# Will this change to a Trainium2 kernel pass its check?

The kernel runs 3 model parts in a row (granite350, mixerl, yuan) on the 8 cores of one Trainium2 chip. It is written with Tile and Bass and kept as a source tree under src/, which a build step joins into one file. The check builds it, runs it in the instruction-level simulator with the race detector on, and compares the outputs with a reference. The source before the change passes.

## The change

~~~diff
--- a/src/common/arena.py
+++ b/src/common/arena.py
@@ -12,7 +12,7 @@
     "g_y": ((8, 128), BF), "m_y": ((3, 128), BF), "part": ((3, 1024), BF), "parts": ((3, 8, 128), BF),
 }
 GRANITE_FRONT = {
-    "g_x": ((8, 1024), BF), "g_wqkv": ((8, 256), BF), "g_cs": ((8, 2, 32), BF),     "g_rstd": ((8,), F32), "g_junk": ((8, 128), BF), "g_xt": ((2, 8, 128), BF), "g_ss": ((8,), F32), "g_ssg0": ((8, 3), F32), "g_ssg1": ((8, 5), F32), "g_csr": ((2, 32), F32), "g_t1": ((3, 2, 32), F32), "g_t2": ((3, 2, 32), F32),
+    "g_x": ((8, 1024), BF), "g_wqkv": ((8, 256), BF), "g_cs": ((8, 2, 32), BF),     "g_rstd": ((8,), F32), "g_junk": ((8, 128), BF), "g_xt": ((2, 8, 128), BF), "g_ss": ((8,), F32), "g_ssg": ((8, 8), F32), "g_csr": ((2, 32), F32), "g_t1": ((3, 2, 32), F32), "g_t2": ((3, 2, 32), F32),
     "g_qk": ((2, 192), BF), "g_q": ((8, 2, 128), BF), "g_k": ((1024,), BF), "g_v": ((8, 66), BF), "g_nmx": ((2, 2), F32),
     "g_nm": ((2,), BF), "g_p": ((8, 2, 128), BF), "g_rs": ((2,), F32), "g_mixn": ((128,), BF),
 }
--- a/src/common/stream.py
+++ b/src/common/stream.py
@@ -1,8 +1,8 @@
-RING = 8
-def issue(k, n, load):
+RING, DEPTH = 16, 3
+def issue(k, n, load, depth=RING):
     ready, dst, src = load
-    if n >= RING:
-        k.nc.sync.wait_ge(k.ring[n % RING], 16 * (n // RING))
+    if n >= depth:
+        k.nc.sync.wait_ge(k.ring[(n - depth) % RING], 16 * ((n - depth) // RING + 1))
     if ready:
         k.nc.sync.wait_ge(*ready)
     k.nc.sync.dma_start(out=dst, in_=src).then_inc(k.ring[n % RING], 16)
--- a/src/granite350/plan.py
+++ b/src/granite350/plan.py
@@ -7,10 +7,10 @@
     "granite350_w_gate": (None, ALL), "granite350_w_up": (None, ALL), "granite350_w_down": (ALL, None), "granite350_g_m": (ALL,),
 }
 FIRST = 0
-LOAD = {"xs": 1, "rows": 2, "wqkv": 3, "cs": 9, "wo": 15, "wgu": 18, "wd": 22}
-X = [0, 6, 8, 16, 17, 20, 21, 23]
-ROWS_OF_OTHERS = [7, 11, 12, 13, 14]
-STATS = [(0, 3), (3, 8)]
+LOAD = {"wqkv": 1, "rows": 4, "cs": 5, "xs": 7, "wo": 15, "wgu": 18, "wd": 22}
+X = [0, 8, 9, 16, 17, 20, 21, 23]
+ROWS_OF_OTHERS = range(10, 15)
+STATS = [(0, 1), (1, 3), (3, 8)]
 OUT = [(0, 3), (3, 8)]
 COUNT = 24
 def loads(k):
@@ -23,9 +23,9 @@
         src = k.ins[name].rearrange("(c p) -> c p", p=P)
         return m.rows[ROWS[to] : ROWS[to] + src.shape[0], :], src
     cs = [(m.g_cs[:, :, i], rows(n)) for i, n in enumerate(("cos", "sin"))]
-    out = [x[0], (m.g_xs[:], rows("x")[:, :, bass.ds(core * P, P)]), row("g_a", "granite350_g_a")]
-    out += [(m.g_wqkv[:, :, 0:128], rows("w_q")), (m.g_wqkv[:, :, 128:192], rows("w_k")), (m.g_wqkv[:, :, 192:256], rows("w_v"))]
-    out += [x[1], row("g_m", "granite350_g_m"), x[2], *cs, row("b_tu", "mixerl_b_tu0"), row("b_td", "mixerl_b_td0"), row("b_up", "mixerl_b_c0up"), row("y_g", "yuan_g_m")]
+    out = [x[0], (m.g_wqkv[:, :, 0:128], rows("w_q")), (m.g_wqkv[:, :, 128:192], rows("w_k")), (m.g_wqkv[:, :, 192:256], rows("w_v"))]
+    out += [row("g_a", "granite350_g_a"), *cs, (m.g_xs[:], rows("x")[:, :, bass.ds(core * P, P)]), x[1], x[2]]
+    out += [row("g_m", "granite350_g_m"), row("b_tu", "mixerl_b_tu0"), row("b_td", "mixerl_b_td0"), row("b_up", "mixerl_b_c0up"), row("y_g", "yuan_g_m")]
     out += [(m.g_wo[:], rows("w_o")), x[3], x[4], (m.g_wgu[:, :, 0:256], rows("w_gate")), (m.g_wgu[:, :, 256:512], rows("w_up"))]
     out += [x[5], x[6], (m.g_wd[:], rows("w_down")), x[7]]
     assert len(out) == COUNT
--- a/src/granite350/scales.py
+++ b/src/granite350/scales.py
@@ -2,22 +2,29 @@
 from src.common.isa import F
 from src.common.stream import RING
 from src.granite350.config import EPS
-from src.granite350.plan import LOAD, STATS
+from src.granite350.plan import LOAD, STATS, X as LOADS_X
 def squares(k, g, at, left):
     nc, m = k.nc, k.t
     pe, act, dve, pool = at
-    n, (a, b) = LOAD["xs"], STATS[g]
+    n, (a, b) = (LOADS_X[0] if g == 0 else LOAD["xs"]), STATS[g]
     nc.scalar.wait_ge(k.ring[n % RING], 16 * (n // RING + 1))
+    if g == 0:
+        nc.scalar.activation(out=m.g_junk[:].rearrange("p t n -> p (t n)"), in_=m.g_x[:, 0], func=F.Square, scale=2.0**-5, accum_out=m.g_ss[:, 0:1]).then_inc(k.act, 1)
+        left["squares"] = (k.act, act + 1)
+        return pe, act + 1, dve, pool
+    nc.scalar.wait_ge(*left["squares"])
     for t in range(a, b):
         nc.scalar.activation(out=m.g_junk[:, t], in_=m.g_xs[:, t], func=F.Square, scale=2.0**-5, accum_out=m.g_ss[:, t : t + 1]).then_inc(k.act, 1)
     nc.gpsimd.wait_ge(k.act, act + b - a)
-    to = (m.g_ssg0, m.g_ssg1)[g]
-    exchange.gather(k, to[:], m.g_ss[:, a:b], k.ss_in[g])
+    exchange.gather(k, m.g_ssg[:, :, a:b], m.g_ss[:, a:b], k.ss_in[g - 1])
     return pe, act + b - a, dve, pool
 def scales(k, g, at, left):
     m, (a, b) = k.t, STATS[g]
-    sums = (m.g_ssg0, m.g_ssg1)[g][:].rearrange("p r t -> p t r")
-    at = rms.scale(k, at, sums, m.g_rstd[:, a:b], EPS, (k.ss_in[g], exchange.PIECE))
+    if g == 0:
+        k.nc.vector.wait_ge(*left["squares"])
+        at = rms.inverse_root(k, at, m.g_ss[:, 0:1], m.g_rstd[:, 0:1], EPS)
+    else:
+        at = rms.scale(k, at, m.g_ssg[:, :, a:b].rearrange("p r t -> p t r"), m.g_rstd[:, a:b], EPS, (k.ss_in[g - 1], exchange.PIECE))
     for t in range(a, b):
         left["rstd", t] = (k.pool, at[3])
     return at
--- a/src/mixerl/channels.py
+++ b/src/mixerl/channels.py
@@ -29,9 +29,9 @@
 def up(k, j, at, left):
     nc, m = k.nc, k.t
     pe, act, dve, pool = at
-    n = LOAD["wup"]
     b = k.banks[HIDDEN[j]][:, 0 : TILES * P]
-    nc.tensor.wait_ge(k.ring[n % RING], 16 * (n // RING + 1))
+    for n in range(LOAD["wup"], LOAD["wup"] + 8 if j == 0 else LOAD["wup"]):
+        nc.tensor.wait_ge(k.ring[n % RING], 16 * (n // RING + 1))
     nc.tensor.wait_ge(k.h2_in, exchange.PIECE)
     nc.tensor.wait_ge(*left["bank", HIDDEN[j]])
     group.product(nc, b, [(m.m_wup[:, r, j * P : j * P + P], m.m_h2g[:, r]) for r in range(8)]).then_inc(k.pe, 1)
@@ -43,8 +43,8 @@
     nc, m = k.nc, k.t
     pe, act, dve, pool = at
     banks = (MIXED_UP, HIDDEN[0:2], HIDDEN[2:4])[i]
-    n = LOAD["wdn"]
-    nc.tensor.wait_ge(k.ring[n % RING], 16 * (n // RING + 1))
+    for n in range(LOAD["wdn"], LOAD["wdn"] + 8 if i == 0 else LOAD["wdn"]):
+        nc.tensor.wait_ge(k.ring[n % RING], 16 * (n // RING + 1))
     for half, b in enumerate(banks):
         nc.tensor.wait_ge(*left["bank", b])
         for j in range(4):
--- a/src/mixerl/plan.py
+++ b/src/mixerl/plan.py
@@ -4,14 +4,18 @@
 SPEC = {f"mixerl_{n}": (ALL,) for n in ("g_t0", "b_t0", "g_c0", "b_c0", "b_c0up", "b_c0down")}
 SPEC |= {"mixerl_w_c0up": (None, ALL), "mixerl_w_c0down": (ALL, None)}
 FIRST = before.FIRST + before.COUNT
-LOAD = {"vec": FIRST, "wtu": FIRST + 5, "wtd": FIRST + 6, "wup": FIRST + 7, "wdn": FIRST + 8}
-COUNT = 9
+LOAD = {"vec": FIRST, "wtu": FIRST + 5, "wtd": FIRST + 8, "wup": FIRST + 10, "wdn": FIRST + 18}
+COUNT = 26
 def loads(k):
     m = k.t
     g = {n[len("mixerl_") :]: v for n, v in k.ins.items() if n.startswith("mixerl_")}
     rows = lambda name: g[name].rearrange("(c p) n -> p c n", p=P)
     out = [(m.m_row[0:1, i], g[n].rearrange("(o n) -> o n", o=1)) for i, n in enumerate(("g_t0", "b_t0", "g_c0", "b_c0", "b_c0down"))]
-    out += [(m.m_wtu[:], rows("w_tu0")), (m.m_wtd[:], rows("w_td0")), (m.m_wup[:], rows("w_c0up")), (m.m_wdn[:], rows("w_c0down"))]
+    for to, name, at_once in ((m.m_wtu, "w_tu0", 1), (m.m_wtd, "w_td0", 2), (m.m_wup, "w_c0up", 1)):
+        blocks = to.shape[1]
+        out += [(to[:, c : c + at_once], rows(name)[:, c : c + at_once]) for c in range(0, blocks, at_once)]
+    for c in range(4):
+        out += [(m.m_wdn[:, c, a : a + 512], rows("w_c0down")[:, c, a : a + 512]) for a in (0, 512)]
     assert len(out) == COUNT
     return out
 
--- a/src/mixerl/tokens.py
+++ b/src/mixerl/tokens.py
@@ -7,8 +7,8 @@
 def up(k, at, left):
     nc, m = k.nc, k.t
     pe, act, dve, pool = at
-    n = LOAD["wtu"]
-    nc.tensor.wait_ge(k.ring[n % RING], 16 * (n // RING + 1))
+    for n in range(LOAD["wtu"], LOAD["wtu"] + 3):
+        nc.tensor.wait_ge(k.ring[n % RING], 16 * (n // RING + 1))
     for i in range(TILES):
         nc.tensor.wait_ge(*left["h", 0, i])
         for j, b in enumerate(HIDDEN):
@@ -26,9 +26,9 @@
 def down(k, i, at, left):
     nc, m = k.nc, k.t
     pe, act, dve, pool = at
-    n = LOAD["wtd"]
     bank = MIXED_UP[i % 2]
-    nc.tensor.wait_ge(k.ring[n % RING], 16 * (n // RING + 1))
+    for n in (LOAD["wtd"], LOAD["wtd"] + 1):
+        nc.tensor.wait_ge(k.ring[n % RING], 16 * (n // RING + 1))
     nc.tensor.wait_ge(*left["u"])
     nc.tensor.wait_ge(*left["bank", bank])
     b = k.banks[bank][:, 0:P]
--- a/src/order.py
+++ b/src/order.py
@@ -1,6 +1,6 @@
 ORDER = [
-    ("consts",), ("turn", 0), ("prepare",), ("squares", 0), ("scales", 0), ("turn", 1), ("project", 0), ("others",), ("squares", 1), ("project", 1),
-    ("split", 0), ("peak", 0, 0), ("split", 1), ("turn", 2), ("scales", 1), ("row", 0), ("turn", 3), ("peak", 1, 0), ("project", 2), ("weights", 0),
+    ("consts",), ("turn", 0), ("prepare",), ("squares", 0), ("squares", 1), ("scales", 0), ("scales", 1), ("turn", 1), ("project", 0), ("others",), ("squares", 2), ("project", 1),
+    ("split", 0), ("peak", 0, 0), ("split", 1), ("turn", 2), ("scales", 2), ("row", 0), ("turn", 3), ("peak", 1, 0), ("project", 2), ("weights", 0),
     ("norm", 0), ("row", 1), ("split", 2), ("project", 3), ("mix", 0), ("peak", 2, 0), ("send", 0), ("weights", 1), ("norm", 1), ("split", 3),
     ("peak", 2, 1), ("turn", 4), ("mix", 1), ("turn", 5), ("send", 1), ("row", 2), ("resid", 0), ("project", 4), ("rturn", 0), ("peak", 3, 0),
     ("weights", 2), ("norm", 2), ("peak", 3, 1), ("resid", 1), ("project", 5), ("row", 3), ("rturn", 1), ("mix", 2), ("split", 4), ("gate", 0),
--- a/src/schedule.py
+++ b/src/schedule.py
@@ -12,16 +12,13 @@
     "mhand": mixer_finish.hand_over, "msend": mixer_finish.send,
     "fold": fold.fold, "yscale": gate.scales, "ygate": gate.gate, "yhid": gate.hidden, "yturn": gate.turn, "ydn": down.down, "yadd": down.add,
 }
-GAP = 3
 def run(k):
+    for n, load in enumerate(granite_plan.loads(k)):
+        stream.issue(k, n, (None, *load))
+    for n, load in enumerate([(None, *load) for load in mixer_plan.loads(k)] + yuan_plan.loads(k), mixer_plan.FIRST):
+        stream.issue(k, n, load, stream.DEPTH)
     left = {("bank", b): (k.pe, 0) for b in range(8)}
     at = (0, 0, 0, 0)
-    for n, load in enumerate(granite_plan.loads(k), granite_plan.FIRST):
-        stream.issue(k, n, (None, *load))
-    later = [(None, *load) for load in mixer_plan.loads(k)] + yuan_plan.loads(k)
-    for i, (what, *args) in enumerate(order.ORDER):
+    for what, *args in order.ORDER:
         at = STEPS[what](k, *args, at, left)
-        if i % GAP == 0 and i // GAP < len(later):
-            k.nc.sync.wait_ge(k.pe, at[0])
-            stream.issue(k, mixer_plan.FIRST + i // GAP, later[i // GAP])
 
--- a/src/yuan/down.py
+++ b/src/yuan/down.py
@@ -7,7 +7,7 @@
     nc, m = k.nc, k.t
     pe, act, dve, pool = at
     banks = (4 * i + 1, 4 * i + 2) if h == 0 else (4 * i + 3, 4 * i)
-    for n in range(LOAD["wd"], LOAD["wd"] + 6):
+    for n in range(LOAD["wd"], LOAD["wd"] + 24 if (i, h) == (0, 0) else LOAD["wd"]):
         nc.tensor.wait_ge(k.ring[n % RING], 16 * (n // RING + 1))
     nc.tensor.wait_ge(*left["y turned", i])
     for q, b in enumerate(banks):
--- a/src/yuan/plan.py
+++ b/src/yuan/plan.py
@@ -5,7 +5,7 @@
 SPEC = {"yuan_w_gate": (None, ALL), "yuan_w_up": (None, ALL), "yuan_w_down": (ALL, None)}
 FIRST = before.FIRST + before.COUNT
 LOAD = {"w": FIRST, "wd": FIRST + 32}
-COUNT = 38
+COUNT = 56
 def loads(k):
     m = k.t
     out = []
@@ -14,7 +14,8 @@
             for i, n in enumerate(("yuan_w_gate", "yuan_w_up")):
                 ready = (k.fold, 2 * c - 3 + i) if half and c > 1 else None
                 out.append((ready, to[:, i * HIDDEN : i * HIDDEN + HIDDEN], k.ins[n][row : row + P]))
-    out += [(None, m.y_wd[0:n, j], k.ins["yuan_w_down"][a : a + n]) for j, (a, n) in enumerate(BLOCKS)]
+    for j, (a, n) in enumerate(BLOCKS):
+        out += [(None, m.y_wd[0:n, j, b : b + 512], k.ins["yuan_w_down"][a : a + n, b : b + 512]) for b in range(0, 2048, 512)]
     assert len(out) == COUNT
     return out
 
~~~

## Review

The change replaces ring waits, splits loads and enlarges the ring to 16 semaphores. This look is to find which files and lines use RING, k.ring, DEPTH or GAP over the whole of src.

~~~text
$ grep -rnE 'RING|\.ring|DEPTH|GAP|LOAD\[' src
src/schedule.py:15:GAP = 3
src/schedule.py:24:        if i % GAP == 0 and i // GAP < len(later):
src/schedule.py:26:            stream.issue(k, mixer_plan.FIRST + i // GAP, later[i // GAP])
src/common/kit.py:3:from src.common.stream import RING
src/common/kit.py:8:    k.ring = [nc.alloc_semaphore(f"load{i}") for i in range(RING)]
src/common/stream.py:1:RING = 8
src/common/stream.py:4:    if n >= RING:
src/common/stream.py:5:        k.nc.sync.wait_ge(k.ring[n % RING], 16 * (n // RING))
src/common/stream.py:8:    k.nc.sync.dma_start(out=dst, in_=src).then_inc(k.ring[n % RING], 16)
src/granite350/output.py:4:from src.common.stream import RING
src/granite350/output.py:18:    n = LOAD["wo"]
src/granite350/output.py:19:    nc.tensor.wait_ge(k.ring[n % RING], 16 * (n // RING + 1))
src/granite350/output.py:23:    n = LOAD["xs"]
src/granite350/output.py:24:    nc.vector.wait_ge(k.ring[n % RING], 16 * (n // RING + 1))
src/granite350/front.py:4:from src.common.stream import RING
src/granite350/front.py:12:    nc.tensor.wait_ge(k.ring[n % RING], 16 * (n // RING + 1))
src/granite350/front.py:35:        for n in (LOAD["cs"], LOAD["cs"] + 1):
src/granite350/front.py:36:            nc.vector.wait_ge(k.ring[n % RING], 16 * (n // RING + 1))
src/granite350/ffn.py:4:from src.common.stream import RING
src/granite350/ffn.py:15:    for n in (LOAD["wgu"], LOAD["wgu"] + 1):
src/granite350/ffn.py:16:        nc.tensor.wait_ge(k.ring[n % RING], 16 * (n // RING + 1))
src/granite350/ffn.py:40:    n = LOAD["wd"]
src/granite350/ffn.py:41:    nc.tensor.wait_ge(k.ring[n % RING], 16 * (n // RING + 1))
src/granite350/prepare.py:4:from src.common.stream import RING
src/granite350/prepare.py:9:    n = LOAD["rows"]
src/granite350/prepare.py:10:    nc.tensor.wait_ge(k.ring[n % RING], 16 * (n // RING + 1))
src/granite350/prepare.py:13:    for n in range(LOAD["wqkv"], LOAD["wqkv"] + 3):
src/granite350/prepare.py:14:        nc.vector.wait_ge(k.ring[n % RING], 16 * (n // RING + 1))
src/granite350/prepare.py:23:        nc.tensor.wait_ge(k.ring[n % RING], 16 * (n // RING + 1))
src/granite350/scales.py:3:from src.common.stream import RING
src/granite350/scales.py:9:    n, (a, b) = LOAD["xs"], STATS[g]
src/granite350/scales.py:10:    nc.scalar.wait_ge(k.ring[n % RING], 16 * (n // RING + 1))
src/mixerl/tokens.py:4:from src.common.stream import RING
src/mixerl/tokens.py:10:    n = LOAD["wtu"]
src/mixerl/tokens.py:11:    nc.tensor.wait_ge(k.ring[n % RING], 16 * (n // RING + 1))
src/mixerl/tokens.py:29:    n = LOAD["wtd"]
src/mixerl/tokens.py:31:    nc.tensor.wait_ge(k.ring[n % RING], 16 * (n // RING + 1))
src/mixerl/channels.py:4:from src.common.stream import RING
src/mixerl/channels.py:32:    n = LOAD["wup"]
src/mixerl/channels.py:34:    nc.tensor.wait_ge(k.ring[n % RING], 16 * (n // RING + 1))
(52 lines in all)
~~~

The grep printed 40 of 52 lines; users include kit.py line 8, prepare.py, front.py, ffn.py and output.py. Loads 24 and 25 now wait only for loads 21 and 22, not 8 and 9. Which lines did the list cut in yuan?

~~~text
$ grep -rnE 'RING|\.ring|LOAD|nc\.sync|k\.fold|wait_ge\(k\.ring' src/yuan
src/yuan/down.py:3:from src.common.stream import RING
src/yuan/down.py:5:from src.yuan.plan import LOAD
src/yuan/down.py:10:    for n in range(LOAD["wd"], LOAD["wd"] + 6):
src/yuan/down.py:11:        nc.tensor.wait_ge(k.ring[n % RING], 16 * (n // RING + 1))
src/yuan/gate.py:15:    nc.tensor.wait_ge(k.fold, 16)
src/yuan/plan.py:7:LOAD = {"w": FIRST, "wd": FIRST + 32}
src/yuan/plan.py:15:                ready = (k.fold, 2 * c - 3 + i) if half and c > 1 else None
src/yuan/fold.py:3:from src.common.stream import RING
src/yuan/fold.py:5:from src.yuan.plan import LOAD
src/yuan/fold.py:12:        cols, n = slice(i * HIDDEN, i * HIDDEN + HIDDEN), LOAD["w"] + 4 * c + i
src/yuan/fold.py:13:        nc.scalar.wait_ge(k.ring[n % RING], 16 * (n // RING + 1))
src/yuan/fold.py:15:            nc.scalar.wait_ge(k.fold, 2 * c - 1 + i)
src/yuan/fold.py:18:        nc.vector.wait_ge(k.ring[n % RING], 16 * (n // RING + 1))
src/yuan/fold.py:20:        nc.vector.scalar_tensor_tensor(out=m.y_w[:, c, cols], in0=m.y_stage[:, c % 2, cols], scalar=columns.col(k, "y_g", 8 + c), in1=m.y_fold[:, i], op0=A.mult, op1=A.add).then_inc(k.fold, 1)
~~~

The ring order depends on how DMA completions are ordered and how the simulator models semaphore races. Which library lines mention semaphore races?

~~~text
$ grep -rnE '[Ss]emaphore race|semaphore_race|SemaphoreRace|sem.*race|race.*sem' lib/concourse
(library or docs, not printed)
~~~

Loads go through the sync engine. The stub race_detector.pyi names SemaphoreRace at line 42. Which documentation lines state how the race detector treats semaphores raised by several DMA copies in flight?

~~~text
$ grep -rnE '(in flight|outstanding|same semaphore|one semaphore|complet).*(semaphore|sem)|SemaphoreRace' docs
(library or docs, not printed)
~~~

The search in docs pointed to line 152 of the DMA engine page, which warns of two copies sharing one semaphore. What do the lines around it say about several copies in flight on one semaphore?

~~~text
$ cat -n docs/trainium-docs/engines/05-dma-engines.md | sed -n '146,180p'
(library or docs, not printed)
~~~

The stub's part after line 123 may define how waits and increments are checked. Which entries in lines 124 to 203 concern semaphores and queues?

~~~text
$ cat -n lib/concourse/race_detector.pyi | sed -n '124,203p'
(library or docs, not printed)
~~~

Which ring waits does prepare.py make for rows?

~~~text
$ cat -n src/granite350/prepare.py | sed -n '1,60p'
1	from src.common import columns
2	from src.common.arena import PEAKS
3	from src.common.isa import A
4	from src.common.stream import RING
5	from src.granite350.plan import LOAD, ROWS_OF_OTHERS
6	def fold(k, at, left):
7	    nc, m = k.nc, k.t
8	    nc.tensor.wait_ge(*left["ident"])
9	    n = LOAD["rows"]
10	    nc.tensor.wait_ge(k.ring[n % RING], 16 * (n // RING + 1))
11	    pe, act, dve, pool = columns.turn(k, 0, k.banks[PEAKS], at)
12	    left["bank", PEAKS] = (k.dve, dve)
13	    for n in range(LOAD["wqkv"], LOAD["wqkv"] + 3):
14	        nc.vector.wait_ge(k.ring[n % RING], 16 * (n // RING + 1))
15	    nc.vector.wait_ge(k.dve, dve)
16	    for c in range(8):
17	        nc.vector.tensor_scalar(out=m.g_wqkv[:, c], in0=m.g_wqkv[:, c], scalar1=columns.col(k, "g_a", c), scalar2=None, op0=A.mult).then_inc(k.dve, 1)
18	    left["w_qkv"] = (k.dve, dve + 8)
19	    return pe, act, dve + 8, pool
20	def others(k, at, left):
21	    nc = k.nc
22	    for n in ROWS_OF_OTHERS:
23	        nc.tensor.wait_ge(k.ring[n % RING], 16 * (n // RING + 1))
24	    nc.tensor.wait_ge(*left["bank", PEAKS])
25	    at = columns.turn(k, 1, k.banks[PEAKS], at)
26	    left["columns"] = left["bank", PEAKS] = (k.dve, at[2])
27	    return at
~~~

Loads 10 to 14 of the new order are rows of vectors. Which partition counts does ROWS give them, and where do g_ss, g_junk and g_x occur?

~~~text
$ grep -rnE 'ROWS|def inverse_root|def scale|def gather|g_ss|g_junk\b|g_x\b|g_x\[|g_rstd|"rstd"|"squares"|m_row\b' src
src/schedule.py:7:    "consts": consts.emit, "prepare": prepare.fold, "others": prepare.others, "squares": scales.squares, "scales": scales.scales, "turn": front.turn, "project": front.project, "split": front.split,
src/common/arena.py:8:MIXER_W = {"m_wtu": ((3, 512), BF), "m_wtd": ((4, 384), BF), "m_wup": ((8, 512), BF), "m_wdn": ((4, 1024), BF), "m_row": ((5, 128), BF), "m_vec": ((5, 128), BF)}
src/common/arena.py:15:    "g_x": ((8, 1024), BF), "g_wqkv": ((8, 256), BF), "g_cs": ((8, 2, 32), BF),     "g_rstd": ((8,), F32), "g_junk": ((8, 128), BF), "g_xt": ((2, 8, 128), BF), "g_ss": ((8,), F32), "g_ssg0": ((8, 3), F32), "g_ssg1": ((8, 5), F32), "g_csr": ((2, 32), F32), "g_t1": ((3, 2, 32), F32), "g_t2": ((3, 2
src/common/rms.py:2:def inverse_root(k, at, x, out, eps):
src/common/rms.py:9:def scale(k, at, sums, out, eps, landed):
src/common/columns.py:2:ROWS = {"g_a": 0, "g_m": 32, "b_tu": 33, "b_td": 37, "b_up": 40, "y_g": 44}
src/common/columns.py:15:    return k.t.cols[:, ROWS[name] + i : ROWS[name] + i + 1]
src/common/exchange.py:2:def gather(k, out, mine, landed, pattern="R p f -> S p R f", **sizes):
src/order.py:2:    ("consts",), ("turn", 0), ("prepare",), ("squares", 0), ("scales", 0), ("turn", 1), ("project", 0), ("others",), ("squares", 1), ("project", 1),
src/granite350/front.py:14:    group.turn(nc, b, [m.g_x[:, t, c * P : c * P + P] for c in range(8)], m.ident).then_inc(k.pe, 1)
src/granite350/front.py:29:    rstd = m.g_rstd[:, t : t + 1]
src/granite350/front.py:33:    nc.vector.wait_ge(*left["rstd", t])
src/granite350/plan.py:2:from src.common.columns import ROWS
src/granite350/plan.py:12:ROWS_OF_OTHERS = [7, 11, 12, 13, 14]
src/granite350/plan.py:21:    x = [(m.g_x[:, t], g["x"][t * P : t * P + P]) for t in range(8)]
src/granite350/plan.py:24:        return m.rows[ROWS[to] : ROWS[to] + src.shape[0], :], src
src/granite350/prepare.py:5:from src.granite350.plan import LOAD, ROWS_OF_OTHERS
src/granite350/prepare.py:22:    for n in ROWS_OF_OTHERS:
src/granite350/scales.py:12:        nc.scalar.activation(out=m.g_junk[:, t], in_=m.g_xs[:, t], func=F.Square, scale=2.0**-5, accum_out=m.g_ss[:, t : t + 1]).then_inc(k.act, 1)
src/granite350/scales.py:14:    to = (m.g_ssg0, m.g_ssg1)[g]
src/granite350/scales.py:15:    exchange.gather(k, to[:], m.g_ss[:, a:b], k.ss_in[g])
src/granite350/scales.py:17:def scales(k, g, at, left):
src/granite350/scales.py:19:    sums = (m.g_ssg0, m.g_ssg1)[g][:].rearrange("p r t -> p t r")
src/granite350/scales.py:20:    at = rms.scale(k, at, sums, m.g_rstd[:, a:b], EPS, (k.ss_in[g], exchange.PIECE))
src/granite350/scales.py:22:        left["rstd", t] = (k.pool, at[3])
src/mixerl/norm.py:29:def scale(k, n, at, left):
src/mixerl/plan.py:13:    out = [(m.m_row[0:1, i], g[n].rearrange("(o n) -> o n", o=1)) for i, n in enumerate(("g_t0", "b_t0", "g_c0", "b_c0", "b_c0down"))]
src/mixerl/prepare.py:10:    row, vec = (x[:].rearrange("p i n -> p (i n)") for x in (m.m_row, m.m_vec))
src/yuan/gate.py:5:def scales(k, i, at, left):
~~~

In channels.py and yuan/down.py the changed ring waits now stand under j == 0, i == 0 and (i, h) == (0, 0), so the order of steps matters. What is the order of steps, as given by every line of order.py?

~~~text
$ grep -rnE . src/order.py
1:ORDER = [
2:    ("consts",), ("turn", 0), ("prepare",), ("squares", 0), ("scales", 0), ("turn", 1), ("project", 0), ("others",), ("squares", 1), ("project", 1),
3:    ("split", 0), ("peak", 0, 0), ("split", 1), ("turn", 2), ("scales", 1), ("row", 0), ("turn", 3), ("peak", 1, 0), ("project", 2), ("weights", 0),
4:    ("norm", 0), ("row", 1), ("split", 2), ("project", 3), ("mix", 0), ("peak", 2, 0), ("send", 0), ("weights", 1), ("norm", 1), ("split", 3),
5:    ("peak", 2, 1), ("turn", 4), ("mix", 1), ("turn", 5), ("send", 1), ("row", 2), ("resid", 0), ("project", 4), ("rturn", 0), ("peak", 3, 0),
6:    ("weights", 2), ("norm", 2), ("peak", 3, 1), ("resid", 1), ("project", 5), ("row", 3), ("rturn", 1), ("mix", 2), ("split", 4), ("gate", 0),
7:    ("turn", 6), ("peak", 4, 0), ("weights", 3), ("peak", 4, 1), ("norm", 3), ("hturn", 0), ("send", 2), ("split", 5), ("peak", 4, 2), ("resid", 2),
8:    ("down", 0), ("peak", 4, 3), ("rturn", 2), ("mix", 3), ("row", 4), ("gate", 1), ("peak", 5, 0), ("fold", 0), ("project", 6), ("hturn", 1),
9:    ("peak", 5, 1), ("weights", 4), ("split", 6), ("norm", 4), ("peak", 5, 2), ("down", 1), ("peak", 5, 3), ("mix", 4), ("turn", 7), ("row", 5),
10:    ("gate", 2), ("peak", 6, 0), ("project", 7), ("fold", 1), ("send", 3), ("hturn", 2), ("peak", 6, 1), ("send", 4), ("weights", 5), ("add", 1),
11:    ("peak", 6, 2), ("down", 2), ("peak", 6, 3), ("split", 7), ("row", 6), ("norm", 5), ("add", 0), ("peak", 7, 0), ("resid", 3), ("mix", 5),
12:    ("peak", 7, 1), ("resid", 4), ("rturn", 3), ("peak", 7, 2), ("mstat", 0, 1), ("add", 2), ("peak", 7, 3), ("mstat", 0, 0), ("mstat", 0, 2),
13:    ("send", 5), ("weights", 6), ("row", 7), ("norm", 6), ("gate", 3), ("mvec",), ("home", 0), ("mcenter", 0), ("mix", 6), ("mscale", 0), ("weights", 7), ("send", 6),
14:    ("rturn", 4), ("hturn", 3), ("mup",), ("norm", 7), ("mix", 7), ("resid", 5), ("down", 3), ("mdn", 0), ("mdn", 1), ("mstat", 1, 0), ("mdn", 2),
15:    ("send", 7), ("mstat", 1, 1), ("mstat", 1, 2), ("gate", 4), ("hturn", 4), ("mcenter", 1), ("add", 3), ("mscale", 1), ("rturn", 5), ("resid", 6),
16:    ("mout",), ("resid", 7), ("down", 4), ("gate", 5), ("rturn", 6), ("hturn", 5), ("fold", 2), ("rturn", 7), ("add", 4), ("fold", 3), ("fold", 4),
17:    ("mcup", 2), ("mcup", 3), ("fold", 5), ("mcup", 0), ("mcup", 1), ("mcdn", 0), ("mcdn", 1), ("gate", 6), ("mbias",), ("madd", 0), ("fold", 6),
18:    ("msend", 0), ("down", 5), ("madd", 1), ("mhand", 0), ("hturn", 6), ("mcdn", 2), ("msend", 1), ("down", 6), ("mhand", 1), ("gate", 7),
19:    ("hturn", 7), ("madd", 2), ("msend", 2), ("down", 7), ("add", 6), ("add", 5), ("fold", 7), ("add", 7), ("home", 1), ("yscale", 0), ("ygate", 0, 0),
20:    ("ygate", 0, 1), ("yhid", 0, 0), ("yhid", 0, 1), ("yscale", 1), ("ygate", 1, 1), ("yturn", 0), ("ygate", 1, 0), ("yhid", 1, 1), ("yhid", 1, 0),
21:    ("ydn", 0, 0), ("yturn", 1), ("ydn", 0, 1), ("ydn", 1, 0), ("yadd", 0, 0), ("ydn", 1, 1), ("yadd", 0, 1), ("yadd", 1, 0), ("yadd", 1, 1),
22:]
~~~

ORDER line 17 runs mcup 2 and 3 before mcup 0, so the new wait at j equal 0 comes after two reads of m_wup: hazard A. Loads 26 to 29 reuse slots of rows loads: hazard B. Hazard A depends on what the tensor engine has waited for before mcup 2. What do the steps up and down in channels.py wait for, and what do they read?

~~~text
$ cat -n src/mixerl/channels.py | sed -n '1,64p'
1	from src.common import columns, exchange, parts, pe as group
2	from src.common.arena import HIDDEN, MIXED_UP
3	from src.common.isa import A, BF, F, P
4	from src.common.stream import RING
5	from src.mixerl.config import TILES
6	from src.mixerl.plan import LOAD
7	def hand_out(k, at, left):
8	    nc, m = k.nc, k.t
9	    pe, act, dve, pool = at
10	    bank = MIXED_UP[1]
11	    b = k.banks[bank][:].bitcast(BF)[:, 0 : TILES * P]
12	    nc.tensor.wait_ge(*left["bank", bank])
13	    for i in range(TILES):
14	        nc.tensor.wait_ge(*left["h", 1, i])
15	        mm = nc.tensor.transpose(b[:, i * P : i * P + P], m.m_hb[:, i], m.ident[:])
16	    mm.then_inc(k.pe, 1)
17	    nc.vector.wait_ge(k.pe, pe + 1)
18	    nc.vector.tensor_copy(m.m_h2t[:], b).then_inc(k.dve, 1)
19	    left["bank", bank] = (k.dve, dve + 1)
20	    nc.gpsimd.wait_ge(k.dve, dve + 1)
21	    exchange.gather(k, m.m_h2g[:], m.m_h2t[:], k.h2_in)
22	    return pe + 1, act, dve + 1, pool
23	def add_bias(k, at, left):
24	    nc, m = k.nc, k.t
25	    nc.vector.wait_ge(*left["h", 1, TILES - 1])
26	    nc.vector.tensor_tensor(out=m.m_x2[:], in0=m.m_x2[:], in1=m.m_vec[:, 4:5].broadcast_to([P, TILES, P]), op=A.add).then_inc(k.dve, 1)
27	    left["x2 + b"] = (k.dve, at[2] + 1)
28	    return at[0], at[1], at[2] + 1, at[3]
29	def up(k, j, at, left):
30	    nc, m = k.nc, k.t
31	    pe, act, dve, pool = at
32	    n = LOAD["wup"]
33	    b = k.banks[HIDDEN[j]][:, 0 : TILES * P]
34	    nc.tensor.wait_ge(k.ring[n % RING], 16 * (n // RING + 1))
35	    nc.tensor.wait_ge(k.h2_in, exchange.PIECE)
36	    nc.tensor.wait_ge(*left["bank", HIDDEN[j]])
37	    group.product(nc, b, [(m.m_wup[:, r, j * P : j * P + P], m.m_h2g[:, r]) for r in range(8)]).then_inc(k.pe, 1)
38	    nc.scalar.wait_ge(k.pe, pe + 1)
39	    nc.scalar.activation(out=m.m_hid[:, j], in_=b, func=F.Gelu_apprx_tanh, bias=columns.col(k, "b_up", j)).then_inc(k.act, 1)
40	    left["hid", j] = left["bank", HIDDEN[j]] = (k.act, act + 1)
41	    return pe + 1, act + 1, dve, pool
42	def down(k, i, at, left):
43	    nc, m = k.nc, k.t
44	    pe, act, dve, pool = at
45	    banks = (MIXED_UP, HIDDEN[0:2], HIDDEN[2:4])[i]
46	    n = LOAD["wdn"]
47	    nc.tensor.wait_ge(k.ring[n % RING], 16 * (n // RING + 1))
48	    for half, b in enumerate(banks):
49	        nc.tensor.wait_ge(*left["bank", b])
50	        for j in range(4):
51	            if (i, half) == (0, 0):
52	                nc.tensor.wait_ge(*left["hid", j])
53	            mm = nc.tensor.matmul(k.banks[b][:], lhsT=m.m_hid[:, j, i * P : i * P + P], rhs=m.m_wdn[:, j, half * 512 : half * 512 + 512], start=j == 0, stop=j == 3)
54	        mm.then_inc(k.pe, 1)
55	    return parts.spread(k, parts.MIXER[i], (pe + 2, act, dve, pool), banks, left)
~~~

ORDER has fold 0 to fold 4 before mcup 2. Does fold.py wait for loads after the wup loads, and which engine and semaphore pass that knowledge on?

~~~text
$ cat -n src/yuan/fold.py | sed -n '1,30p'
1	from src.common import columns
2	from src.common.isa import A, F
3	from src.common.stream import RING
4	from src.yuan.config import HIDDEN
5	from src.yuan.plan import LOAD
6	def fold(k, c, at, left):
7	    nc, m = k.nc, k.t
8	    pe, act, dve, pool = at
9	    nc.scalar.wait_ge(*left["columns"])
10	    nc.vector.wait_ge(*left["columns"])
11	    for i in range(2):
12	        cols, n = slice(i * HIDDEN, i * HIDDEN + HIDDEN), LOAD["w"] + 4 * c + i
13	        nc.scalar.wait_ge(k.ring[n % RING], 16 * (n // RING + 1))
14	        if c > 0:
15	            nc.scalar.wait_ge(k.fold, 2 * c - 1 + i)
16	        nc.scalar.activation(out=m.y_fold[:, i], in_=m.y_w[:, c, cols], func=F.Copy, scale=columns.col(k, "y_g", c)).then_inc(k.act, 1)
17	        n += 2
18	        nc.vector.wait_ge(k.ring[n % RING], 16 * (n // RING + 1))
19	        nc.vector.wait_ge(k.act, act + 1 + i)
20	        nc.vector.scalar_tensor_tensor(out=m.y_w[:, c, cols], in0=m.y_stage[:, c % 2, cols], scalar=columns.col(k, "y_g", 8 + c), in1=m.y_fold[:, i], op0=A.mult, op1=A.add).then_inc(k.fold, 1)
21	    return pe, act + 2, dve, pool
~~~

Fold waits on scalar and vector for loads from 50 on, so hazard A closes if the vector engine passes this to mout and then mcup 2. The step mout waits for left h 1, set outside channels.py. Which engine produces it in norm.py, and after what?

~~~text
$ cat -n src/mixerl/norm.py | sed -n '1,60p'
1	from src.common import exchange, rms
2	from src.common.isa import A
3	from src.mixerl.config import EPS, TILES
4	def block(k, n):
5	    return k.t.g_y if n == 0 else k.t.m_x2
6	def stats(k, n, i, at, left):
7	    nc, m = k.nc, k.t
8	    pe, act, dve, pool = at
9	    nc.vector.wait_ge(*left["y0" if n == 0 else "x2", i])
10	    nc.vector.bn_stats(out=m.m_bs[:, n, i], in_=block(k, n)[:, i]).then_inc(k.dve, 1)
11	    if i == TILES - 1:
12	        nc.gpsimd.wait_ge(k.dve, dve + 1)
13	        exchange.gather(k, m.m_bg[:, n], m.m_bs[:, n], k.stat_in[n], "R p i s -> S p i R s")
14	    return pe, act, dve + 1, pool
15	def center(k, n, at, left):
16	    nc, m = k.nc, k.t
17	    pe, act, dve, pool = at
18	    nc.vector.wait_ge(k.stat_in[n], exchange.PIECE)
19	    for i in range(TILES):
20	        nc.vector.bn_aggr(out=m.m_mv[:, i], in_=m.m_bg[:, n, i].rearrange("p r s -> p (r s)")).then_inc(k.dve, 1)
21	    nc.vector.wait_ge(k.dve, dve + 3)
22	    rms.inverse_root(k, (pe, act, dve + 3, pool), m.m_mv[:, :, 1], m.m_rs[:], EPS)
23	    nc.vector.wait_ge(*left["m_vec"])
24	    for i in range(TILES):
25	        nc.vector.scalar_tensor_tensor(out=m.m_h[:, i], in0=block(k, n)[:, i], scalar=m.m_mv[:, i, 0:1], in1=m.m_vec[:, 2 * n], op0=A.subtract, op1=A.mult).then_inc(k.dve, 1)
26	        left["centered", n, i] = (k.dve, dve + 5 + i)
27	    left["deviation", n] = (k.pool, pool + 1)
28	    return pe, act, dve + 7, pool + 1
29	def scale(k, n, at, left):
30	    nc, m = k.nc, k.t
31	    pe, act, dve, pool = at
32	    nc.vector.wait_ge(*left["deviation", n])
33	    for i in range(TILES):
34	        nc.vector.wait_ge(*left["centered", n, i])
35	        nc.vector.scalar_tensor_tensor(out=m.m_hb[:, i], in0=m.m_h[:, i], scalar=m.m_rs[:, i : i + 1], in1=m.m_vec[:, 2 * n + 1], op0=A.mult, op1=A.add).then_inc(k.dve, 1)
36	        left["h", n, i] = (k.dve, dve + 1 + i)
37	    return pe, act, dve + 3, pool
~~~

In norm.py, vector makes h 1, after fold 1 in ORDER, so mout carries the wup loads to mcup 2: hazard A closes. Hazard B is still open, for the semaphores of loads 10 to 13. Hazard B weighs most. Which result does the check print for the changed kernel?

## Verdict

1. The change sets RING to 16. Loads 16 to 23 wait 16 back; later loads wait 3 back. Before, stream.py lines 4 and 5 made each load from 8 on wait for the previous load on its own semaphore.
2. Hazard B: load 24 waits for load 21, 25 for 22, 26 for 23. Loads 24 to 36 reuse the semaphores of loads 8 to 20, and ahead of each of them sync has no wait for the load whose semaphore it reuses. The DMA page (line 152) says that two copies in flight on one semaphore can satisfy a wait early. The stub (lines 125 to 143, prove_dma_ring_prefix) says of a copy whose increment comes wholly from its listed descriptors, with no rest from the sequencer: knowing that all the listed rings are write-complete beyond those descriptors includes knowing that the increment has landed. Loads 10 to 13 (g_m, b_tu, b_td, b_up) span few partitions (ROWS gives b_tu 4, b_td 3, b_up 4), so they likely have a rest. Loads 26 to 29 meet these counts while prepare.py line 23 waits for them. Open; likely fires.
3. Hazard A: mcup 2 and 3 precede mcup 0, which now holds the wup wait. Fold 0 and 1 make vector wait for loads after wup; norm.py line 36 and channels.py line 14 pass that to tensor before mcup 2. Closed. mcdn 0 and ydn 0 0 come first in ORDER.
4. g_ssg slices are disjoint by STATS; the layout of the gather with strided output was not read: open, lighter.
5. Result: likely a semaphore race on the ring.

Forecast: semaphore race.

## The check

~~~text
tile_stack_granite350_mixerl_yuan.py: 36 modules, 1043 lines
E   concourse.bass_interp.WorkerRaceCondition: Worker process crashed during simulation: 1 (exit code 1), 2 (exit code 1), 3 (exit code 1), 4 (exit code 1), 5 (exit code 1), 6 (exit code 1), 7 (exit code 1), 8 (exit code 1)
E   Worker 1 raised bass_rust.SemaphoreRace: SP (I-222) increments semaphore 115:load10 from 16 to 32 and is not ordered after PE (I-498)'s wait for it >= 16, which can be met by SP (I-195) (incremented it to 16) and also by this update: on hardware the wait may pass after either.
E   (The other workers' errors are in this exception's `raised`, and on stderr.)
1 failed
~~~

## Finding the cause

The check answered with a semaphore race: SP raises load10 from 16 to 32 with no order after PE's wait for 16, as hazard B had it. The patch makes each load past the ring wait for the previous load on its own semaphore. Does the check then report any other race?

The message names load10: SP instruction 222 raises it from 16 to 32, while PE instruction 498 waits for 16, which SP instruction 195 or this update can meet. Ring slot 10 serves load 10 (g_m) and load 26, the third m_row copy. PE's wait stands in prepare.py line 23. The change set it off in stream.py: with depth 3, load 26 waits for load 23 in slot 7, and no earlier sync wait covers load 10: the waits on the way there are for loads 0 to 7 and then 21 and 22, and load 10 spans few partitions, so it likely has a rest from the sequencer, and knowing the rings write-complete does not show that its increment has landed. Before the change, a load waited for the previous load on its own semaphore. The patch adds that wait where depth is below RING; loads 0 to 23 keep depth 16, with which loads 16 to 23 already have it, while loads 0 to 15 are the first on their semaphores.

~~~diff
--- a/src/common/stream.py
+++ b/src/common/stream.py
@@ -3,6 +3,8 @@
     ready, dst, src = load
     if n >= depth:
         k.nc.sync.wait_ge(k.ring[(n - depth) % RING], 16 * ((n - depth) // RING + 1))
+    if depth < RING <= n:
+        k.nc.sync.wait_ge(k.ring[n % RING], 16 * (n // RING))
     if ready:
         k.nc.sync.wait_ge(*ready)
     k.nc.sync.dma_start(out=dst, in_=src).then_inc(k.ring[n % RING], 16)
~~~

The check likely passes: load 26 is issued after load 10 has landed, and loads 24 to 36 get the same order. The added waits are on loads that are already issued and wait for no later step, so a deadlock is not expected; the g_ssg layout remains the lighter risk.

~~~text
tile_stack_granite350_mixerl_yuan.py: 36 modules, 1045 lines
Relative error of output 0 in the simulator: 1.579e-03
Relative error of output 1 in the simulator: 3.311e-03
Relative error of output 2 in the simulator: 4.403e-03
1 passed
~~~

## Why

In src/common/stream.py the change made loads from 24 on wait for the load three places earlier, no longer for the previous load on their own semaphore. Loads 10 (g_m) and 26 (m_row) both raise load10, and no sync wait ahead of load 26 covered load 10. So PE's wait for 16 in src/granite350/prepare.py could be met by either load, and the run raised SemaphoreRace. The patch put load 26 behind load 10's full count, and the check passed. It added such waits for all loads from 24 on, so the runs do not isolate the other reused slots.

In the source before the change and in the version that passed, each load reusing a ring semaphore followed a sync wait for the previous load's full count there; in the failing version load 26 had no such wait.

Read before the verdict: docs/trainium-docs/engines/05-dma-engines.md:146-180, lib/concourse/race_detector.pyi:124-203, src/granite350/prepare.py:1-60, src/mixerl/channels.py:1-64, src/yuan/fold.py:1-30, src/mixerl/norm.py:1-60.
